# Will this change to a Trainium2 kernel pass its check?

The kernel runs 3 model parts in a row (eva02, sana, gemma270) on the 8 cores of one Trainium2 chip. It is written with Tile and Bass and kept as a source tree under src/, which a build step joins into one file. The check builds it, runs it in the instruction-level simulator with the race detector on, and compares the outputs with a reference. The source before the change passes.

## The change

~~~diff
--- a/src/common/arena.py
+++ b/src/common/arena.py
@@ -1,7 +1,7 @@
 from concourse import mybir
 F32, BF16 = mybir.dt.float32, mybir.dt.bfloat16
 SLOT, SLOTS = 7168, 14
-SIZES = {"consts": 6400, "rows": 5120, "cache": 34816, "land": 19200, "work": 46848, "ring": SLOTS * SLOT}
+SIZES = {"consts": 6656, "rows": 5120, "cache": 34816, "land": 19520, "work": 46272, "ring": SLOTS * SLOT}
 REGIONS, TOTAL = {}, 0
 for _name, _size in SIZES.items():
     REGIONS[_name] = (TOTAL, _size)
--- a/src/common/consts.py
+++ b/src/common/consts.py
@@ -14,6 +14,7 @@
         self.half = arena.place("tables_b", [128, 3, 128], BF16, "consts", 1024)
         self.small = arena.place("small", [128, 8], F32, "consts", 1792)
         self.ident, self.rot, self.ones = (self.half[:, i, :] for i in range(3))
+        self.first = arena.place("first_rows", [128, 128], BF16, "consts", 6400)
         self.eps = {1e-6: self.small[:, 0:1], 1e-5: self.small[:, 1:2]}
         self.landed = tc.alloc_semaphore("tables")
     def load(self, queue):
@@ -23,6 +24,11 @@
         for v, ap in self.eps.items():
             nc.vector.memset(ap, v)
         nc.vector.memset(self.half[:, 2, :], 1.0)
+        n = s.dve.sig(nc.vector.memset(self.first[:], 0.0))
+        s.dve.wait(s.dve, n)
+        for p in (0, 64):
+            s.dve.sig(nc.vector.memset(self.first[p:p + 1, :], 1.0))
+        s.uses(self.first)
     def cast(self, s):
         nc = self.nc
         s.dve.wait_dma(self.landed, 16)
--- a/src/eva02/attention.py
+++ b/src/eva02/attention.py
@@ -48,7 +48,7 @@
     s.pe.wait(*pr.read["val", 1])
     def between(r):
         if r == 1:
-            warm(4, 2)
+            warm(4, 4)
         mx.unit(4 + r // 2, r % 2, 3)
     end = mix.chunk(0, 2, rows, between)
     mx.prepare(1)
@@ -64,5 +64,5 @@
         s.hold_all([mix.s_read[i][0], (s.pe, s.pe.n)], env.arena.pairs[i])
     mix.divide(1, 3, end, on_act=True)
     names = ("a0", "a1", "a2", "a3", "b0", "b1", "b2", "b3", "w_gain", "bias", "raw", "trig", "turn_a", "turn_b", "qk", "val", "probs", "m_row", "max_part", "max_neg", "max_t", "recip", "mix")
-    s.uses(*(t[n] for n in names), env.consts.half)
+    s.uses(*(t[n] for n in names), env.consts.half, env.consts.first)
 
--- a/src/eva02/mixing.py
+++ b/src/eva02/mixing.py
@@ -37,8 +37,7 @@
         k, slot = self.ahead[r] if r < 2 else self._dots(ch, r)
         c5 = slice(ch * 512, ch * 512 + 512)
         for h in range(2):
-            one = slice(h * 64, h * 64 + 1)
-            v = nc.tensor.matmul(self.ar.pairs[k][:, h * 512:h * 512 + 512], self.c.ones[one, :], t["m_row"][one, c5], start=False, stop=True)
+            v = nc.tensor.matmul(self.ar.pairs[k][:, h * 512:h * 512 + 512], self.c.first[ROWS[h], :], t["m_row"][ROWS[h], c5], start=False, stop=True)
         p = s.pe.sig(v)
         if self.p_read[slot]:
             s.act.wait(*self.p_read[slot])
--- a/src/eva02/own_norm.py
+++ b/src/eva02/own_norm.py
@@ -46,6 +46,7 @@
         s.act.wait(s.pe, xh_read[i])
         a = s.act.sig(nc.scalar.copy(t[f"a{i}"][:].rearrange("p k c -> p (k c)"), ar.bank16(i)))
         s.hold(s.act, a, t[f"a{i}"], ar.pairs[i // 2])
+    s.pool.sig(nc.gpsimd.memset(t["m_row"][:], 0.0))
     expand(env, s, t)
     statistics(0)
     statistics(1)
@@ -65,7 +66,7 @@
     table(env, s, t, 1)
     nc.scalar.preload_act_table_set("natural_log_exp_and_others")
     spin(nc, s, ar, 6, c.ident, t["expand"][:, 0, 0:512], 2, [(s.dve, done)])
-    s.uses(t["x4"], t["xh"], t["x_own"], t["w_gain"], t["bias"], env.rows.tile, t["angles"], t["expand"], t["trig"], ar.pairs[3], ar.pairs[2])
+    s.uses(t["m_row"], t["x4"], t["xh"], t["x_own"], t["w_gain"], t["bias"], env.rows.tile, t["angles"], t["expand"], t["trig"], ar.pairs[3], ar.pairs[2])
 def biases(env, s, t):
     nc, ar, v, w = env.nc, env.arena, env.vec_n, env.stream.peek(0)
     s.dve.wait(s.dve, v.ready)
--- a/src/eva02/plan.py
+++ b/src/eva02/plan.py
@@ -16,7 +16,7 @@
     "bias": ([128, 3], F32, "work", 44032),
     "bias16": ([128, 8], BF16, "work", 44064),
     "x2": ([128, 1024], F32, "work", 0),
-    "h2T": ([128, 8, 128], BF16, "work", 35840),
+    "h2T": ([128, 8, 128], BF16, "land", 17472),
     "silu": ([128, 3, 448], BF16, "work", 6144),
     "hid": ([128, 2, 1344], BF16, "work", 8832),
     "hidT": ([128, 2, 11, 128], BF16, "work", 14208),
--- a/src/gemma270/plan.py
+++ b/src/gemma270/plan.py
@@ -19,7 +19,7 @@
         size = 4 if dt == F32 else 2
         for n in shape[1:]:
             size *= n
-        if at + size > 46848:
+        if at + size > 46272:
             at = 0
         out[name] = (shape, dt, "work", at)
         at += -(-size // 32) * 32
--- a/src/sana/attend.py
+++ b/src/sana/attend.py
@@ -31,7 +31,7 @@
         cols = slice(n * 384, n * 384 + 384)
         env.rows.open(c.ones, ar.bank(5 + n)[:, 0:384], "s_b_o", cols)
         nc.tensor.matmul(ar.bank(5 + n)[:, 0:384], c.ident, t["y"][:, cols], start=False, stop=False)
-    spin(nc, s, ar, 4, c.ident, t["hT_s"][:].rearrange("p a b -> p (a b)")[:, 0:512], 6, [])
+    spin(nc, s, ar, 4, c.ident, t["hT_s"][:].rearrange("p a b -> p (a b)")[:, 0:512], 8, [])
 def gather_states(env, s, t, free):
     nc, ar, bd = env.nc, env.arena, t["bd"]
     ps = ar.bank(3)[:, 0:297].rearrange("p (j f) -> p j f", f=33)
@@ -48,7 +48,7 @@
         for dst, src in ((bd[r, :, q * 32:q * 32 + 32], ps[r, :, 0:32]), (bd[r, :, 128 + q:129 + q], ps[r, :, 32:33])):
             n = lane.sig(nc.vector.tensor_copy(dst, src) if lane is s.dve else nc.scalar.copy(dst, src))
         got.append((lane, n))
-    spin(nc, s, ar, 4, env.consts.ident, t["hT_s"][:].rearrange("p a b -> p (a b)")[:, 0:512], 6, free)
+    spin(nc, s, ar, 4, env.consts.ident, t["hT_s"][:].rearrange("p a b -> p (a b)")[:, 0:512], 8, free)
     return got
 def mix(env, s, t, q, bd):
     nc, ar = env.nc, env.arena
--- a/src/sana/enter.py
+++ b/src/sana/enter.py
@@ -14,7 +14,7 @@
     norm.chunk(x[:, 0:128])
     norm.chunk(x[:, 512:1024], (s.dve, b))
     norm.finish()
-    spin(nc, s, ar, 7, env.consts.ident, t["hidT"][:, 0, 0:4, :].rearrange("p a b -> p (a b)"), 8, [])
+    spin(nc, s, ar, 7, env.consts.ident, t["hidT"][:, 0, 0:4, :].rearrange("p a b -> p (a b)"), 14, [])
     s.pe.wait(s.dve, b)
     for n in range(3):
         env.rows.open(env.consts.ones, ar.bank(n)[:, 0:384], "s_b_k", slice(n * 384, n * 384 + 384))
--- a/src/sana/layer.py
+++ b/src/sana/layer.py
@@ -37,7 +37,7 @@
     section, nc = env.lanes.section, env.nc
     with section("s_up") as s:
         down = []
-        spin(nc, s, env.arena, 4, env.consts.ident, t["h2T_s"][:, 0:4, :].rearrange("p a b -> p (a b)"), 5, [])
+        spin(nc, s, env.arena, 4, env.consts.ident, t["h2T_s"][:, 0:4, :].rearrange("p a b -> p (a b)"), 8, [])
         par = mlp.up(env, s, t, 1, t["h2T_s_par"], up, (4, 5, 6), [], True)
         done = mlp.down(env, s, t, 1, down, (7, 0, 1), par, False, [])
         for n in range(3):
--- a/src/sana/mlp.py
+++ b/src/sana/mlp.py
@@ -15,7 +15,7 @@
     for n, _ in loads:
         env.stream.give(s, n, p)
     norm.finish()
-    spin(nc, s, ar, 0, env.consts.ident, t["mixT"][:].rearrange("p a b -> p (a b)")[:, 0:512], 4, [])
+    spin(nc, s, ar, 0, env.consts.ident, t["mixT"][:].rearrange("p a b -> p (a b)")[:, 0:512], 7, [])
     return norm
 def second_norm(env, s, t, norm, free):
     nc, ar, xh, v = env.nc, env.arena, t["xh_s"], env.vec_b
~~~

## Review

The diff moves h2T from work offset 35840 to land offset 17472, shrinks work to 46272 and adds first_rows at consts 6400. In src/eva02/plan.py, which the diff edits, which tiles sit in land and work, at which offsets, and where does m_row lie?

~~~text
$ cat -n src/eva02/plan.py | sed -n '1,60p'
1	from src.common.ops import BF16, F32
2	PLAN = {
3	    "trig": ([128, 2, 1024], BF16, "work", 0),
4	    "expand": ([128, 2, 1024], BF16, "work", 4096),
5	    "angles": ([128, 2, 8, 32], BF16, "work", 8192),
6	    "raw": ([128, 3, 1024], BF16, "work", 9216),
7	    "x4": ([128, 4, 1024], BF16, "work", 15360),
8	    "xh": ([128, 2, 1024], BF16, "work", 9216),
9	    "w_gain": ([128, 3, 8, 128], BF16, "work", 23552),
10	    "turn_a": ([128, 2, 512], F32, "work", 15360),
11	    "turn_b": ([128, 2, 512], F32, "work", 19456),
12	    "probs": ([128, 6, 2, 512], BF16, "work", 23552),
13	    "recip": ([128, 512], F32, "work", 35840),
14	    "x_own": ([128, 1024], BF16, "work", 39936),
15	    "xh_m": ([128, 1024], BF16, "work", 37888),
16	    "bias": ([128, 3], F32, "work", 44032),
17	    "bias16": ([128, 8], BF16, "work", 44064),
18	    "x2": ([128, 1024], F32, "work", 0),
19	    "h2T": ([128, 8, 128], BF16, "work", 35840),
20	    "silu": ([128, 3, 448], BF16, "work", 6144),
21	    "hid": ([128, 2, 1344], BF16, "work", 8832),
22	    "hidT": ([128, 2, 11, 128], BF16, "work", 14208),
23	    "y": ([128, 1152], BF16, "work", 19840),
24	    "part_out": ([128, 1024], BF16, "work", 37888),
25	    "stat": ([128, 2, 18], F32, "consts", 5952),
26	    "stat_all": ([128, 2, 2, 18], F32, "consts", 6112),
27	    "own": ([128, 8, 128], BF16, "land", 0),
28	    "h2T_par": ([128, 8, 128], BF16, "land", 2048),
29	    "part_in": ([128, 1024], BF16, "land", 4096),
30	    "stat_par": ([128, 2, 18], F32, "land", 6144),
31	    "val": ([128, 8, 128], BF16, "cache", 18432),
32	    "qk": ([128, 2, 1024], BF16, "cache", 20480),
33	    "m_row": ([128, 1024], BF16, "cache", 24576),
34	    "mix": ([128, 8, 128], BF16, "cache", 26624),
35	    "max_part": ([128, 8, 2, 2], F32, "cache", 28672),
36	    "max_neg": ([128, 2, 8], BF16, "cache", 28800),
37	    "max_t": ([128, 4, 2], F32, "cache", 28864),
38	}
39	PLAN |= {f"{h}{i}": ([128, 8, 128], BF16, "cache", 8192 * n + 2048 * i) for n, h in enumerate("ab") for i in range(4)}
~~~

src/eva02/plan.py shows h2T at work 35840 shared with recip before, and m_row at cache 24576 to 26624. The diff sends h2T to land 17472 to 19520, where eva02 lists nothing above stat_par. Which other tiles in src/ are placed in land, cache or consts, and at which offsets?

~~~text
$ grep -rnE '"(land|cache|consts)"|46848|46272|19200|SIZES|REGIONS' src
src/sana/plan.py:18:    "every": ([128, 8, 297], BF16, "land", 6336),
src/sana/plan.py:19:    "h2T_s_par": ([128, 9, 128], BF16, "land", 11104),
src/sana/plan.py:20:    "part_s_in": ([128, 1152], BF16, "land", 13408),
src/common/norm.py:3:    p = lambda n, w, o: arena.place(f"{name}_{n}", [128, w], F32, "consts", at + o)
src/common/arena.py:4:SIZES = {"consts": 6400, "rows": 5120, "cache": 34816, "land": 19200, "work": 46848, "ring": SLOTS * SLOT}
src/common/arena.py:5:REGIONS, TOTAL = {}, 0
src/common/arena.py:6:for _name, _size in SIZES.items():
src/common/arena.py:7:    REGIONS[_name] = (TOTAL, _size)
src/common/arena.py:18:        start, length = REGIONS[region]
src/common/consts.py:13:        self.full = arena.place("tables_f", [128, 2, 128], F32, "consts", 0)
src/common/consts.py:14:        self.half = arena.place("tables_b", [128, 3, 128], BF16, "consts", 1024)
src/common/consts.py:15:        self.small = arena.place("small", [128, 8], F32, "consts", 1792)
src/common/vectors.py:9:        self.rows = arena.place(name + "_rows", [128, 128], BF16, "consts", at + 512)
src/common/vectors.py:10:        self.cols = arena.place(name + "_cols", [128, 128], F32, "consts", at)
src/gemma270/plan.py:15:    out = {"KT": ([128, 2, 2, 2176], BF16, "cache", 17408), "V": ([128, 2, 17, 256], BF16, "cache", 0),
src/gemma270/plan.py:16:           "x_in": ([128, 8, 10], BF16, "land", 15712), "x2_all": ([128, 8, 10], F32, "land", 15872), "parts": ([128, 8, 80], BF16, "land", 16192)}
src/gemma270/plan.py:22:        if at + size > 46848:
src/eva02/plan.py:25:    "stat": ([128, 2, 18], F32, "consts", 5952),
src/eva02/plan.py:26:    "stat_all": ([128, 2, 2, 18], F32, "consts", 6112),
src/eva02/plan.py:27:    "own": ([128, 8, 128], BF16, "land", 0),
src/eva02/plan.py:28:    "h2T_par": ([128, 8, 128], BF16, "land", 2048),
src/eva02/plan.py:29:    "part_in": ([128, 1024], BF16, "land", 4096),
src/eva02/plan.py:30:    "stat_par": ([128, 2, 18], F32, "land", 6144),
src/eva02/plan.py:31:    "val": ([128, 8, 128], BF16, "cache", 18432),
src/eva02/plan.py:32:    "qk": ([128, 2, 1024], BF16, "cache", 20480),
src/eva02/plan.py:33:    "m_row": ([128, 1024], BF16, "cache", 24576),
src/eva02/plan.py:34:    "mix": ([128, 8, 128], BF16, "cache", 26624),
src/eva02/plan.py:35:    "max_part": ([128, 8, 2, 2], F32, "cache", 28672),
src/eva02/plan.py:36:    "max_neg": ([128, 2, 8], BF16, "cache", 28800),
src/eva02/plan.py:37:    "max_t": ([128, 4, 2], F32, "cache", 28864),
src/eva02/plan.py:39:PLAN |= {f"{h}{i}": ([128, 8, 128], BF16, "cache", 8192 * n + 2048 * i) for n, h in enumerate("ab") for i in range(4)}
~~~

The grep shows parts in src/gemma270/plan.py line 16 at land 16192 with 8*80*2 = 1280 bytes, ending at 17472 where h2T would start; KT at cache 17408 covers m_row's bytes. The diff also lowers the wrap limit in this file to 46272. Which gemma tiles does the packer place, and does any move?

~~~text
$ cat -n src/gemma270/plan.py | sed -n '1,40p'
1	from src.common.ops import BF16, F32
2	SMALL = [
3	    ("turn_c", [128, 2, 5, 2], F32), ("mask", [128, 8], BF16), ("k_new", [128, 2, 128], BF16), ("hand", [128, 8, 5, 2], BF16), ("sq", [128, 80], BF16), ("r_x", [128, 2], F32),
4	    ("h", [128, 5, 2], BF16), ("tmp", [128, 10], F32), ("sq_qk", [128, 20], BF16), ("r_qk", [128, 10], F32),
5	    ("qk_n", [128, 5, 2, 2], F32), ("qk_u", [128, 5, 2, 2], F32), ("qk_w", [128, 5, 2, 2], F32), ("q_T", [128, 4, 2, 2], BF16),
6	    ("v_new", [128, 256], BF16), ("m_part", [128, 8], BF16),
7	    ("m_one", [128, 1], F32), ("m_diag", [128, 8], BF16), ("m_all", [128, 8], F32), ("s_sub", [128, 8, 18], F32),
8	    ("p_T", [128, 2, 18, 4], BF16), ("sums", [128, 8], F32), ("mix_g", [128, 4, 2, 2], BF16), ("r_o", [128, 2], F32),
9	    ("y_n", [128, 10], F32), ("x2_g", [128, 5, 2], F32), ("r_m", [128, 16], F32),
10	    ("h_n", [128, 80], F32), ("h2_g", [128, 5, 16], BF16), ("ge", [128, 2, 16], F32), ("hid_g", [128, 2, 16], BF16),
11	    ("part", [128, 80], BF16), ("y_sum", [128, 5, 16], F32), ("out_T", [128, 5, 16], BF16),
12	    ("out_g", [128, 640], BF16),
13	]
14	def plan():
15	    out = {"KT": ([128, 2, 2, 2176], BF16, "cache", 17408), "V": ([128, 2, 17, 256], BF16, "cache", 0),
16	           "x_in": ([128, 8, 10], BF16, "land", 15712), "x2_all": ([128, 8, 10], F32, "land", 15872), "parts": ([128, 8, 80], BF16, "land", 16192)}
17	    at = 40192
18	    for name, shape, dt in SMALL:
19	        size = 4 if dt == F32 else 2
20	        for n in shape[1:]:
21	            size *= n
22	        if at + size > 46848:
23	            at = 0
24	        out[name] = (shape, dt, "work", at)
25	        at += -(-size // 32) * 32
26	    return out
~~~

The gemma packer starts at 40192, and with sizes rounded to 32 the listed tiles put out_g at 44832, ending at 44832+1280 = 46112, below 46272, so no gemma tile wraps. The earlier grep showed sana tiles in land. Does any sana work tile end past 46272, and does part_s_in end before 17472?

~~~text
$ cat -n src/sana/plan.py | sed -n '1,45p'
1	from src.common.ops import BF16, F32
2	PLAN = {
3	    "xh_s": ([128, 1152], BF16, "work", 0),
4	    "state": ([128, 297], BF16, "work", 2304),
5	    "rden": ([128, 3, 12], F32, "work", 2912),
6	    "hT_s": ([128, 9, 128], BF16, "work", 4096),
7	    "kk": ([128, 1152], BF16, "work", 6400),
8	    "vv": ([128, 36, 33], BF16, "work", 8704),
9	    "mix_s": ([128, 1152], BF16, "work", 11104),
10	    "mixT": ([128, 9, 128], BF16, "work", 13408),
11	    "bd": ([128, 9, 132], BF16, "work", 15712),
12	    "qT": ([128, 9, 128], BF16, "work", 22144),
13	    "x3": ([128, 1152], F32, "work", 26752),
14	    "hidT_s": ([128, 2, 12, 128], BF16, "work", 31360),
15	    "h2T_s": ([128, 9, 128], BF16, "work", 37888),
16	    "part_s": ([128, 1152], BF16, "work", 11104),
17	    "y1": ([128, 1152], BF16, "work", 22144),
18	    "every": ([128, 8, 297], BF16, "land", 6336),
19	    "h2T_s_par": ([128, 9, 128], BF16, "land", 11104),
20	    "part_s_in": ([128, 1152], BF16, "land", 13408),
21	}
~~~

Sana's part_s_in ends at 13408+2304 = 15712 and its highest work tile h2T_s at 37888+2304 = 40192, so both regions hold by these plans. The diff adds a pool memset of m_row in own_norm.py. What does the Pool engine wait on before that memset, and which later wait covers its signal in that section?

~~~text
$ cat -n src/eva02/own_norm.py | sed -n '1,72p'
1	import concourse.bass as bass
2	from src.common.norm import RowNorm
3	from src.common.ops import ADD, MULT
4	from src.common.warm import spin
5	def loads(env, s, t, g):
6	    nc, c = env.nc, env.consts
7	    x = lambda q, i: q.dma_start(out=t["x4"][:, i], in_=g("x")[i * 128:i * 128 + 128, :]).then_inc(env.sem(f"x{i}"), 16)
8	    nc.scalar.preload_act_table_set("abs_reciprocal_sqrt_and_small")
9	    x(nc.sync, 0)
10	    c.load(nc.scalar)
11	    x(nc.scalar, 1)
12	    env.vec_n.load(s, nc.scalar, False)
13	    env.stream.pump(s, 1)
14	    x(nc.scalar, 2)
15	    odd = nc.gpsimd.partition_id() % 2
16	    for half in range(2):
17	        first = odd * 512 if half == 0 else 512 - odd * 512
18	        for i, n in enumerate(("cos", "sin")):
19	            src = g(n)[bass.ds(first, 512), :].rearrange("(t p) c -> p t c", p=128)
20	            nc.gpsimd.dma_start(out=t["angles"][:, i, half * 4:half * 4 + 4], in_=src).then_inc(env.sem("angles"), 16)
21	    x(nc.sync, 3)
22	    pid = nc.sync.partition_id()
23	    nc.sync.dma_start(out=t["x_own"][:], in_=g("x")[bass.ds(pid // 2 * 128, 128), :]).then_inc(env.sem("x_own"), 16)
24	    env.vec_a.load(s, nc.sync, True)
25	    env.rows.load(nc.sync)
26	    env.vec_b.load(s, nc.sync, True)
27	def run(env, s, t, g):
28	    nc, ar, c = env.nc, env.arena, env.consts
29	    loads(env, s, t, g)
30	    c.start(s)
31	    norms, xh_read = {}, {}
32	    def statistics(i):
33	        norms[i] = RowNorm(env, s, ("e_a", "e_a2")[i % 2], 1e-6)
34	        s.dve.wait_dma(env.sem(f"x{i}"), 16)
35	        for h in range(2):
36	            norms[i].chunk(t["x4"][:, i, h * 512:h * 512 + 512])
37	        norms[i].finish()
38	    def turn(i):
39	        xh = t["xh"][:, i % 2]
40	        if i > 1:
41	            s.dve.wait(s.pe, xh_read[i - 2])
42	        s.pe.wait(*norms[i].apply(xh, t["x4"][:, i]))
43	        for k in range(8):
44	            v = nc.tensor.transpose(ar.bank16(i)[:, k * 128:k * 128 + 128], xh[:, k * 128:k * 128 + 128], c.ident)
45	        xh_read[i] = s.pe.sig(v)
46	        s.act.wait(s.pe, xh_read[i])
47	        a = s.act.sig(nc.scalar.copy(t[f"a{i}"][:].rearrange("p k c -> p (k c)"), ar.bank16(i)))
48	        s.hold(s.act, a, t[f"a{i}"], ar.pairs[i // 2])
49	    expand(env, s, t)
50	    statistics(0)
51	    statistics(1)
52	    ready = c.cast(s)
53	    s.pe.wait(s.dve, ready)
54	    turn(0)
55	    statistics(2)
56	    turn(1)
57	    statistics(3)
58	    env.vec_n.transpose(s, c.ident, ready, 7)
59	    turn(2)
60	    turn(3)
61	    spin(nc, s, ar, 7, c.ident, t["xh"][:, 0, 0:512], 8, [(s.dve, env.vec_n.ready)])
62	    gains(env, s, t)
63	    done = biases(env, s, t)
64	    table(env, s, t, 0)
65	    table(env, s, t, 1)
66	    nc.scalar.preload_act_table_set("natural_log_exp_and_others")
67	    spin(nc, s, ar, 6, c.ident, t["expand"][:, 0, 0:512], 2, [(s.dve, done)])
68	    s.uses(t["x4"], t["xh"], t["x_own"], t["w_gain"], t["bias"], env.rows.tile, t["angles"], t["expand"], t["trig"], ar.pairs[3], ar.pairs[2])
69	def biases(env, s, t):
70	    nc, ar, v, w = env.nc, env.arena, env.vec_n, env.stream.peek(0)
71	    s.dve.wait(s.dve, v.ready)
72	    b16 = s.dve.sig(nc.vector.tensor_copy(t["bias16"][:], v.cols[:, 8:16]))
~~~

The same plan line 33 gives m_row 1024 bf16 columns, and the diff now multiplies ROWS[h] of it instead of one row per half. Who writes m_row, who reads it, what is ROWS, and where is h2T used as a write target or operand?

~~~text
$ grep -rnE 'm_row|ROWS\b|"h2T"|"parts"|"KT"' src
src/common/exchange.py:4:NAMES = ("h0", "h1", "h2", "h3", "mix", "h_mlp", "stats", "part", "states", "h2_s", "part_s", "tokens", "x2", "parts", "y0", "y1")
src/common/exchange.py:37:    return [t[n][:] for n in ("b0", "b1", "b2", "b3", "own", "h2T_par", "stat_par", "part_in", "every", "h2T_s_par", "part_s_in", "x_in", "x2_all", "parts")]
src/gemma270/layer.py:24:    ex.gather("parts", t["parts"][:], t["part"][:])
src/gemma270/mlp.py:49:        x = nc.tensor.matmul(ar.bank(7)[:, 0:80], env.consts.ident, t["parts"][:, r, :], start=r == 0, stop=r == 7)
src/gemma270/plan.py:15:    out = {"KT": ([128, 2, 2, 2176], BF16, "cache", 17408), "V": ([128, 2, 17, 256], BF16, "cache", 0),
src/gemma270/plan.py:16:           "x_in": ([128, 8, 10], BF16, "land", 15712), "x2_all": ([128, 8, 10], F32, "land", 15872), "parts": ([128, 8, 80], BF16, "land", 16192)}
src/gemma270/cache.py:22:            dst, src = t["KT"][:, b, j, a * 128:z * 128], ar.bank16(bank)[:, 0:(z - a) * 128]
src/gemma270/cache.py:26:    s.uses(t["KT"])
src/gemma270/attend.py:9:                nc.tensor.matmul(ps[:, b, i], t["KT"][:, b, j, i * 128:i * 128 + 128], t["q_T"][:, :, j, b], start=j == 0, stop=j == 1)
src/eva02/mixing.py:3:ROWS = [slice(0, 64), slice(64, 128)]
src/eva02/mixing.py:33:            self.nc.tensor.matmul(self.ar.pairs[k][:, h * 512:h * 512 + 512], qk[ROWS[h], 1, r * 128:r * 128 + 128], qk[ROWS[h], 0, c5], start=True, stop=False)
src/eva02/mixing.py:41:            v = nc.tensor.matmul(self.ar.pairs[k][:, h * 512:h * 512 + 512], self.c.ones[one, :], t["m_row"][one, c5], start=False, stop=True)
src/eva02/mixing.py:56:                v = nc.tensor.matmul(self.ar.pairs[out_pair][ROWS[h], b * 512:b * 512 + 512], lhs, t["probs"][:, slot, h, :], start=r == 0, stop=r == 7)
src/eva02/layer.py:15:    ex.to_partner("h_mlp", t["h2T_par"][:], t["h2T"][:])
src/eva02/gate.py:12:        src, banks, done = t[("h2T", "h2T_par")[tile]], (2 * pair, 2 * pair + 1), []
src/eva02/gate.py:44:    s.uses(t["h2T"], t["h2T_par"], env.consts.half, env.rows.tile)
src/eva02/plan.py:19:    "h2T": ([128, 8, 128], BF16, "work", 35840),
src/eva02/plan.py:33:    "m_row": ([128, 1024], BF16, "cache", 24576),
src/eva02/attention.py:66:    names = ("a0", "a1", "a2", "a3", "b0", "b1", "b2", "b3", "w_gain", "bias", "raw", "trig", "turn_a", "turn_b", "qk", "val", "probs", "m_row", "max_part", "max_neg", "max_t", "recip", "mix")
src/eva02/scores.py:2:ROWS = [slice(0, 64), slice(64, 128)]
src/eva02/scores.py:12:            r = ROWS[h]
src/eva02/scores.py:38:        n = s.dve.sig(nc.vector.tensor_copy(t["m_row"][0:1, c5], ps[0:1, :]))
src/eva02/scores.py:39:        a = s.act.sig(nc.scalar.copy(t["m_row"][64:65, c5], ps[64:65, :]))
src/eva02/hidden.py:34:    spin(nc, s, ar, 6, env.consts.ident, t["h2T"][:].rearrange("p a b -> p (a b)")[:, 0:512], 7, [])
src/eva02/hidden.py:38:    spin(nc, s, ar, 6, env.consts.ident, t["h2T"][:].rearrange("p a b -> p (a b)")[:, 0:512], 3, [])
src/eva02/hidden.py:62:    s.hold(s.pe, last[1], t["hid"], t["h2T"])
src/eva02/mlp_in.py:36:    tiles = [(xh[:, k * 128:k * 128 + 128], q[k // 2], v("e_g_m", k), v("e_b_m", k), t["h2T"][:, k, :]) for k in range(8)]
src/eva02/mlp_in.py:39:        s.hold(*x, t["h2T"], ar.pairs[(1, 1, 3, 3)[i]])
~~~

The prints show ROWS as two 64-row slices, m_row written in scores.py lines 38 and 39 on rows 0 and 64, and the pool memset in own_norm with no wait on s.pool in lines 27 to 68. From those writers: what do the DVE and Act engines wait on before writing m_row, and is a Pool signal among these?

~~~text
$ cat -n src/eva02/scores.py | sed -n '1,50p'
1	from src.common.ops import MAX, MULT, X
2	ROWS = [slice(0, 64), slice(64, 128)]
3	class Maxima:
4	    def __init__(self, env, s, t):
5	        self.s, self.t, self.nc, self.ar, self.c = s, t, env.nc, env.arena, env.consts
6	        self.read = {}
7	    def unit(self, i, half, pair, free=()):
8	        nc, s, qk, banks = self.nc, self.s, self.t["qk"], self.ar.pairs[pair]
9	        for w in list(free) + self.read.get(pair, []):
10	            s.pe.wait(*w)
11	        for h in range(2):
12	            r = ROWS[h]
13	            v = nc.tensor.matmul(banks[:, h * 512:h * 512 + 512], qk[r, 0, i * 128:i * 128 + 128], qk[r, 1, half * 512:half * 512 + 512], start=True, stop=True)
14	        p = s.pe.sig(v)
15	        s.dve.wait(s.pe, p)
16	        n = s.dve.sig(nc.vector.tensor_reduce(out=self.t["max_part"][:, i, half], in_=banks[:].rearrange("p (h c) -> p h c", h=2), axis=X, op=MAX))
17	        self.read[pair] = [(s.dve, n)]
18	    def prepare(self, ch):
19	        nc, s, t = self.nc, self.s, self.t
20	        i4 = slice(ch * 4, ch * 4 + 4)
21	        s.dve.wait(s.dve, s.dve.n)
22	        n = s.dve.sig(nc.vector.tensor_tensor(out=t["max_t"][:], in0=t["max_part"][:, i4, 0], in1=t["max_part"][:, i4, 1], op=MAX))
23	        s.dve.wait(s.dve, n)
24	        self.ready = s.dve.sig(nc.vector.tensor_scalar(out=t["max_neg"][:, :, i4].rearrange("p h i -> p i h"), in0=t["max_t"][:], scalar1=-1.0, scalar2=None, op0=MULT))
25	    def rows(self, ch, bank):
26	        nc, s, t = self.nc, self.s, self.t
27	        for w in self.read[bank // 2]:
28	            s.pe.wait(*w)
29	        s.pe.wait(s.dve, self.ready)
30	        ps = self.ar.bank(bank)
31	        for h in range(2):
32	            for j in range(4):
33	                v = nc.tensor.matmul(ps[h * 64:h * 64 + 1, j * 128:j * 128 + 128], t["max_neg"][:, h, ch * 4 + j:ch * 4 + j + 1], self.c.ident, start=True, stop=True)
34	        p = s.pe.sig(v)
35	        c5 = slice(ch * 512, ch * 512 + 512)
36	        s.dve.wait(s.pe, p)
37	        s.act.wait(s.pe, p)
38	        n = s.dve.sig(nc.vector.tensor_copy(t["m_row"][0:1, c5], ps[0:1, :]))
39	        a = s.act.sig(nc.scalar.copy(t["m_row"][64:65, c5], ps[64:65, :]))
40	        self.read[bank // 2] = [(s.dve, n), (s.act, a)]
41	        return self.read[bank // 2]
~~~

Where are uses, hold, section, sig, wait, place and the lane objects defined in src/?

~~~text
$ grep -rnE 'def |class ' src/common
src/common/rowbias.py:2:class RowBias:
src/common/rowbias.py:3:    def __init__(self, tc, arena, name, region, at, width, entries):
src/common/rowbias.py:8:    def load(self, queue):
src/common/rowbias.py:12:    def wait(self, s):
src/common/rowbias.py:14:    def open(self, ones, out, key, cols, stop=False):
src/common/turn.py:2:class Turner:
src/common/turn.py:3:    def __init__(self, nc, s, arena, ident, tiles, banks, free=(), lanes=None):
src/common/turn.py:6:    def pair(self, i):
src/common/turn.py:28:    def all(self):
src/common/norm.py:2:def scratch(arena, name, at):
src/common/norm.py:5:class RowNorm:
src/common/norm.py:6:    def __init__(self, env, s, site, eps):
src/common/norm.py:10:    def chunk(self, src, *ready):
src/common/norm.py:18:    def finish(self):
src/common/norm.py:24:    def apply(self, out, src):
src/common/warm.py:1:def spin(nc, s, arena, bank, lhsT, rhs, n, ready):
src/common/outputs.py:2:class Gathered:
src/common/outputs.py:3:    def __init__(self, env, name, tile, width, out):
src/common/outputs.py:6:    def send(self, ex):
src/common/outputs.py:9:    def store(self, ex):
src/common/arena.py:9:class Arena:
src/common/arena.py:10:    def __init__(self, nc, ctx):
src/common/arena.py:14:    def place(self, name, shape, dtype, region, at):
src/common/arena.py:21:    def place_all(self, plan):
src/common/arena.py:23:    def bank(self, i):
src/common/arena.py:25:    def bank16(self, i):
src/common/stream.py:2:class Load:
src/common/stream.py:3:    def __init__(self, shape, parts):
src/common/stream.py:5:class Stream:
src/common/stream.py:6:    def __init__(self, tc, arena):
src/common/stream.py:13:    def add(self, loads):
src/common/stream.py:15:    def fence(self, name):
src/common/stream.py:17:    def lift(self, name, s, lane, count):
src/common/stream.py:20:    def slot(self, n):
src/common/stream.py:22:    def view(self, n):
src/common/stream.py:32:    def pump(self, s, upto=None, after=None):
src/common/stream.py:50:    def peek(self, n):
src/common/stream.py:52:    def landed(self, n):
src/common/stream.py:54:    def take(self, s):
src/common/stream.py:60:    def give(self, s, n, count):
(81 lines in all)
~~~

In scores.py lines 36 to 39 DVE and Act wait on PE; the listing was cut before uses, hold or section appeared. Where are uses, hold and section defined, and in which order do the sections of eva02 open?

~~~text
$ grep -rnE 'def (uses|hold|hold_all|section|sig|wait|__exit__|__enter__)\b|with section\(|with .*section\(|Lanes\(|[a-z_]+\.run\(env|cache\.(load|run|keys|build)' src
src/sana/layer.py:26:    with env.lanes.section("s_enter") as s:
src/sana/layer.py:27:        enter.run(env, s, t, hidden.down_own(env, s, t, loads))
src/sana/layer.py:31:    with env.lanes.section("s_attention") as s:
src/sana/layer.py:38:    with section("s_up") as s:
src/sana/layer.py:54:    with section("s_down") as s:
src/schedule.py:35:        sana_layer.enter_section(env, t, ex, eva02_layer.run(env, t, ex))
src/common/rowbias.py:12:    def wait(self, s):
src/common/lanes.py:5:    def sig(self, inst):
src/common/lanes.py:9:    def wait(self, other, n):
src/common/lanes.py:21:    def hold(self, lane, n, *tensors):
src/common/lanes.py:23:    def hold_all(self, waits, *tensors):
src/common/lanes.py:26:    def uses(self, *tensors):
src/common/lanes.py:42:    def section(self, name):
src/common/env.py:11:        self.lanes, self.stream, self.consts = Lanes(tc), Stream(tc, arena), Consts(tc, arena)
src/gemma270/layer.py:4:    with env.lanes.section("g_attention") as s:
src/gemma270/layer.py:20:    with section("g_mlp") as s:
src/gemma270/layer.py:25:    with section("g_final") as s:
src/eva02/layer.py:5:    with section("e_norm") as s:
src/eva02/layer.py:6:        own_norm.run(env, s, t, g)
src/eva02/layer.py:9:    with section("e_attention") as s:
src/eva02/layer.py:10:        attention.run(env, s, t)
src/eva02/layer.py:13:    with section("e_out") as s:
src/eva02/layer.py:14:        loads = mlp_in.run(env, s, t)
src/eva02/layer.py:17:    with section("e_gate") as s:
src/eva02/layer.py:21:    with section("e_down") as s:
src/eva02/attention.py:33:    cache.load_values(env, s, t, s.pe, pr.last)
~~~

The grep points to src/common/lanes.py for uses, hold and section, and to src/eva02/layer.py line 5 onward for e_norm before e_attention. Do the lines of lanes.py make every lane of a section wait on each tile's signals from the previous section, and how are the uses tiles held at Pool's count?

~~~text
$ cat -n src/common/lanes.py | sed -n '1,75p'
1	from contextlib import contextmanager
2	class Lane:
3	    def __init__(self, eng, sem):
4	        self.eng, self.sem, self.n, self.seen = eng, sem, 0, {}
5	    def sig(self, inst):
6	        inst.then_inc(self.sem, 1)
7	        self.n += 1
8	        return self.n
9	    def wait(self, other, n):
10	        if n > self.seen.get(id(other), 0):
11	            self.seen[id(other)] = n
12	            self.eng.wait_ge(other.sem, n)
13	    def wait_dma(self, sem, n):
14	        self.eng.wait_ge(sem, n)
15	class Section:
16	    def __init__(self, nc, sems):
17	        self.pe, self.act, self.dve, self.pool = (
18	            Lane(e, s) for e, s in zip((nc.tensor, nc.scalar, nc.vector, nc.gpsimd), sems)
19	        )
20	        self.done, self.all, self.late, self.norm_read = {}, [], [], {}
21	    def hold(self, lane, n, *tensors):
22	        self.done.setdefault((lane.sem, n), []).extend(t[:] for t in tensors)
23	    def hold_all(self, waits, *tensors):
24	        for w in waits:
25	            self.hold(*w, *tensors)
26	    def uses(self, *tensors):
27	        self.all.extend(tensors)
28	    def close(self):
29	        for tensor, given in self.late:
30	            if not given():
31	                self.hold(self.pe, self.pe.n, tensor)
32	        lanes = [x for x in (self.pe, self.act, self.dve, self.pool) if x.n]
33	        for x in lanes:
34	            self.hold(x, x.n, *self.all)
35	        return self.done
36	class Lanes:
37	    def __init__(self, tc):
38	        self.tc = tc
39	        self.sets = [[tc.alloc_semaphore(f"{e}{i}") for e in ("pe", "act", "dve", "pool")] for i in range(2)]
40	        self.turn = 0
41	    @contextmanager
42	    def section(self, name):
43	        s = Section(self.tc.nc, self.sets[self.turn])
44	        self.turn ^= 1
45	        done = {}
46	        with self.tc.tile_critical(name=name, done=done):
47	            yield s
48	            done.update(s.close())
~~~

lanes.py line 32 collects each lane that has signalled, Pool included, and lines 33 and 34 hold every uses tile at those counts, so the m_row memset enters e_norm's done map; any wait on these counts is made outside these lines. The env.py found beside lanes.py builds Consts and Stream: does it place anything at consts 6400?

~~~text
$ cat -n src/common/env.py | sed -n '1,40p'
1	from src.common.consts import Consts
2	from src.common.lanes import Lanes
3	from src.common.norm import scratch
4	from src.common.rowbias import RowBias
5	from src.common.stream import Stream
6	from src.common.vectors import Vectors
7	NORMS = ("e_a", "e_a2", "e_m", "e_h", "e_p", "s_a", "s_m")
8	class Env:
9	    def __init__(self, tc, arena, ins):
10	        self.tc, self.arena, self.ins, self.nc = tc, arena, ins, tc.nc
11	        self.lanes, self.stream, self.consts = Lanes(tc), Stream(tc, arena), Consts(tc, arena)
12	        e, s, g = (lambda n: ins["eva02_" + n]), (lambda n: ins["sana_" + n]), (lambda n: ins["gemma270_" + n])
13	        self.vec_n = Vectors(tc, arena, "vec_n", 3392, [("e_" + n, e(n)) for n in ("g_a", "b_a", "b_q", "b_k", "b_v")])
14	        self.vec_a = Vectors(tc, arena, "vec_a", 1856, [("e_" + n, e(n)) for n in ("g_m", "b_m", "g_hid", "b_hid")]
15	                             + [("g_" + n, g(n)) for n in ("g_a", "g_a2", "g_m", "g_m2", "g_qn", "g_kn")] + [("g_" + n, g(n)[0, :]) for n in ("cos", "sin")])
16	        self.vec_b = Vectors(tc, arena, "vec_b", 2624, [("s_" + n, s(n)) for n in ("g_a", "b_a", "g_m", "b_m", "b_q", "b_mup")])
17	        self.rows = RowBias(tc, arena, "rows", "rows", 0, 2496, [
18	            ("e_b_down", 0, 0, e("b_down")), ("s_b_mdown", 0, 1344, s("b_mdown")), ("e_b_up", 32, 0, e("b_up")), ("s_b_v", 32, 1344, s("b_v")),
19	            ("e_b_o", 64, 0, e("b_o")), ("s_b_o", 64, 1344, s("b_o")), ("e_b_gate", 96, 0, e("b_gate")), ("s_b_k", 96, 1344, s("b_k"))])
20	        self.expanded = self.h2 = self.normed = None
21	        self.sems, self.norms = {}, {n: scratch(arena, n, 4160 + 256 * i) for i, n in enumerate(NORMS)}
22	    def sem(self, name):
23	        if name not in self.sems:
24	            self.sems[name] = self.tc.alloc_semaphore(name)
25	        return self.sems[name]
~~~

env.py places vec_n at 3392, vectors at 1856 and 2624, and norm scratches from 4160+256*i to 4160+256*6 = 5696, none starting at consts 6400; rows is its own region. The diff also edits attention.py's warm count and uses list. Which bank does warm write at r == 1, and where do the signals of both m_row writers go?

~~~text
$ cat -n src/eva02/attention.py | sed -n '8,67p'
8	    warm = lambda bank, n: spin(env.nc, s, env.arena, bank, env.consts.ident, t["raw"][:, K, 0:512], n, [])
9	    pr.finish((K, 0))
10	    pr.finish((Q, 0))
11	    pr.turn((K, 0))
12	    pr.finish((K, 1))
13	    pr.turn((Q, 0))
14	    env.stream.pump(s, 14, after=(s.pe, pr.last))
15	    pr.matmuls((V, 0), range(2))
16	    pr.turn((K, 1))
17	    pr.matmuls((V, 0), range(2, 5))
18	    for u in ((K, 0), (Q, 0)):
19	        s.pe.wait(*pr.turned[u])
20	    mx.unit(0, 0, 0, [pr.read[K, 1]])
21	    pr.finish((V, 0), range(5, 8))
22	    mx.unit(1, 0, 1, [pr.read[V, 0], pr.read[Q, 0]])
23	    pr.matmuls((Q, 1), range(4))
24	    mx.unit(2, 0, 0)
25	    pr.finish((Q, 1), range(4, 8))
26	    mx.unit(3, 0, 1)
27	    pr.matmuls((V, 1), range(3))
28	    pr.turn((Q, 1), on_pool=True)
29	    s.pe.wait(*pr.turned[K, 1])
30	    mx.unit(0, 1, 0)
31	    pr.finish((V, 1), range(3, 8))
32	    env.stream.give(s, pr.load, pr.last)
33	    cache.load_values(env, s, t, s.pe, pr.last)
34	    mx.unit(1, 1, 1)
35	    pr.values(0, 6, pr.free[6])
36	    mx.unit(2, 1, 0)
37	    pr.values(1, 4, [pr.read[V, 1], pr.read[Q, 1]])
38	    s.pe.wait(*pr.free[7][0])
39	    warm(7, 3)
40	    mx.unit(3, 1, 1)
41	    warm(7, 8)
42	    mx.read[3] = [pr.read["val", 0]]
43	    s.pe.wait(*pr.turned[Q, 1])
44	    mx.prepare(0)
45	    rows = mx.rows(0, 6)
46	    mix.open(0, mx.read[0] + mx.read[1])
47	    warm(7, 2)
48	    s.pe.wait(*pr.read["val", 1])
49	    def between(r):
50	        if r == 1:
51	            warm(4, 2)
52	        mx.unit(4 + r // 2, r % 2, 3)
53	    end = mix.chunk(0, 2, rows, between)
54	    mx.prepare(1)
55	    s.pe.wait(*mix.s_read[0][0])
56	    warm(0, 2)
57	    rows = mx.rows(1, 6)
58	    mix.open(1, [])
59	    warm(7, 2)
60	    mix.divide(0, 2, end, on_act=False)
61	    end = mix.chunk(1, 3, rows, between=lambda r: warm(7, 3) if r == 1 else None)
62	    warm(0, 12)
63	    for i in range(2):
64	        s.hold_all([mix.s_read[i][0], (s.pe, s.pe.n)], env.arena.pairs[i])
65	    mix.divide(1, 3, end, on_act=True)
66	    names = ("a0", "a1", "a2", "a3", "b0", "b1", "b2", "b3", "w_gain", "bias", "raw", "trig", "turn_a", "turn_b", "qk", "val", "probs", "m_row", "max_part", "max_neg", "max_t", "recip", "mix")
67	    s.uses(*(t[n] for n in names), env.consts.half)
~~~

attention.py shows warm(4, 2) already writing bank 4 at r == 1, so the diff changes only its count; rows(0, 6) and rows(1, 6) return both m_row writers and go into mix.chunk. These lines do not show whether PE waits on both in mixing.py, nor who else reads bank 4. Does the changed kernel pass the check?

## Verdict

1. Memory. The diff moves h2T from work 35840 to land 17472, with 8*128*2 = 2048 bytes, ending at 19520, the new land size. parts ends at 16192+1280 = 17472 and part_s_in at 15712, so no listed land tile shares its bytes. first_rows takes consts 6400 to 6656; stat_all ends at 6112+288 = 6400.
2. Shrunk work. The gemma packer ends at 44832+1280 = 46112, below 46272, so no tile wraps. The largest listed ends elsewhere are bias16 at 44080 and h2T_s at 40192. The region sizes changed by +256, +320 and -576, so the total is unchanged.
3. m_row. scores.py lines 38 and 39 write rows 0 and 64 alone. The bias matmul now reads 64 rows per half; the memset makes the others zero, and first is one at rows 0 and 64, so the products should match the old single row.
4. Order. The Pool memset has no direct wait from DVE or Act. lanes.py lines 28 to 35 hold m_row at every signalling lane of e_norm, Pool included, and e_attention uses m_row. That tile_critical turns this into waits is likely, not read. This risk weighs most and is judged to hold.
5. Open: the waits in mixing.py before the m_row read, assumed to cover both returned signals, and the longer spins, which change counts only; their hold against later writers was not read.

Forecast: passes.

## The check

~~~text
tile_stack_eva02_sana_gemma270.py: 42 modules, 1764 lines
Relative error of output 0 in the simulator: 4.780e-03
Relative error of output 1 in the simulator: 4.270e-03
Relative error of output 2 in the simulator: 5.753e-03
1 passed
~~~

## What the pass rests on

The check passed with three relative errors and one pass, which answers that the changed kernel passes but not why. The memset of m_row enters e_norm's done map through uses and close in lanes.py. Where does the library define tile_critical?

~~~text
$ grep -rnE 'tile_critical|done\b.*(dict|map|None|tensor)|not in done' lib/concourse
(library or docs, not printed)
~~~

The grep pointed to lib/concourse/tile_rust.pyi lines 849 to 854, where tile_critical takes done as a map from a semaphore and count to access patterns; the treatment of an unlisted tensor was not in the matched lines. What do the lines there say of an accessed tensor that done omits?

~~~text
$ cat -n lib/concourse/tile_rust.pyi | sed -n '849,927p'
(library or docs, not printed)
~~~

The lines read in tile_rust.pyi give the tile_critical signature and no word on a tensor that done omits. The uses entry for m_row in own_norm.py line 69 or the memset itself could be the thing to take away. Do the pages in docs/ state what becomes of a tensor that a section touches without naming it in done?

~~~text
$ grep -rnE 'done=|`done`|tile_critical' docs
(library or docs, not printed)
~~~

The docs grep answers, at programming-models/02-tile.md line 160, that a section still drains, with a warning, when its done omits a tensor which the context writes or one placed through alloc_sbuf_tensor_at, so removing m_row from uses may lose no order. The content the memset gives to rows that scores.py lines 38 and 39 never write is then the support to take away: does a memset of rows 0 to 63 alone fail?

The Pool memset in own_norm.py gives m_row defined zeros in every row, while scores.py lines 38 and 39 write rows 0 and 64 alone. The bias matmul in mixing.py now reads ROWS[h], 64 rows per half. The zeros in first_rows cannot excuse an unwritten row, since the read itself touches it and zero times NaN is NaN. With the memset cut to rows 0 to 63, rows 65 to 127 stay unwritten, so the matmul for h = 1 should be stopped as a bad read of uninitialized SBUF.

~~~diff
--- a/src/eva02/own_norm.py
+++ b/src/eva02/own_norm.py
@@ -46,7 +46,7 @@
         s.act.wait(s.pe, xh_read[i])
         a = s.act.sig(nc.scalar.copy(t[f"a{i}"][:].rearrange("p k c -> p (k c)"), ar.bank16(i)))
         s.hold(s.act, a, t[f"a{i}"], ar.pairs[i // 2])
-    s.pool.sig(nc.gpsimd.memset(t["m_row"][:], 0.0))
+    s.pool.sig(nc.gpsimd.memset(t["m_row"][0:64, :], 0.0))
     expand(env, s, t)
     statistics(0)
     statistics(1)
~~~

Bad read: the build should go through, and in the simulator the h = 1 bias matmul of mixing.py is likely to be refused for reading uninitialized bytes of m_row in rows 65 to 127.

~~~text
tile_stack_eva02_sana_gemma270.py: 42 modules, 1764 lines
E   concourse.bass_interp.WorkerFailure: Worker process crashed during simulation: 1 (exit code 1), 2 (exit code 1), 3 (exit code 1), 4 (exit code 1), 5 (exit code 1), 6 (exit code 1), 7 (exit code 1), 8 (exit code 1)
E   Worker 1 raised RuntimeError: Attempt to read data for sbuf tensor timed_kernel/m_row_170 (id: 83) accessed memory that's partially uninitialized [len(self.mem_ids) = 153]
E   caused by RuntimeError: in instruction I-2930: OpDebugInfo(OpDebugInfoData { op_name: None, tensorizer_id: None, filename: Some("tile_stack_eva02_sana_gemma270.py"), lineno: Some(406), bass_funcname: Some("eva02_mixing__Mixing._scores"), kernel_name: Some("test_tile_stack_eva02_sana_gemma270:timed_kernel"), 
E   (The other workers' errors are in this exception's `raised`, and on stderr.)
1 failed
~~~

## Why

In src/eva02/mixing.py the bias matmul now reads 64 rows of m_row per half, while src/eva02/scores.py writes rows 0 and 64 alone. The Pool memset in src/eva02/own_norm.py gives the remaining rows zeros, and first_rows holds ones at rows 0 and 64 only. The changed kernel passed; with the memset cut to rows 0 to 63, all eight workers crashed, and worker 1 reported a partially uninitialized read of m_row in _scores of the mixing code. That message names neither the half nor the rows. The runs do not isolate the ordering of the memset before the later writes, the move of h2T to land, or the longer spins.

In these runs the bias matmul held where each m_row row it read had been written, and failed where some had not.

Read before the verdict: src/eva02/plan.py:1-60, src/gemma270/plan.py:1-40, src/sana/plan.py:1-45, src/eva02/own_norm.py:1-72, src/eva02/scores.py:1-50, src/common/lanes.py:1-75, src/common/env.py:1-40, src/eva02/attention.py:8-67.
